# Will this change to a Trainium2 kernel pass its check?

The kernel runs 3 model parts in a row (pythia, gemma, granited) on the 8 cores of one Trainium2 chip. It is written with Tile and Bass and kept as a source tree under src/, which a build step joins into one file. The check builds it, runs it in the instruction-level simulator with the race detector on, and compares the outputs with a reference. The source before the change passes.

## The change

~~~diff
--- a/src/common/rows.py
+++ b/src/common/rows.py
@@ -24,6 +24,11 @@
             nc.gpsimd.tensor_copy(self.select[:, b, ROWS * b : ROWS * (b + 1)], first[:])
     def scatter(self, window, out, parts, key=None):
         window.scatter(out, parts, "R (S i) b f -> S (R i) b f", key)
+    def send_first(self, window, out, parts, key):
+        window.send(lambda rank: [
+            (owner, out[ROWS * rank : ROWS * (rank + 1), 2 * j : 2 * j + 2, :], parts[32 * j + ROWS * owner : 32 * j + ROWS * (owner + 1)])
+            for owner in range(2) for j in range(4)
+        ], 1, out, parts, lambda rank: 0 if rank > 1 else 4 * CORES, key)
     def add_parts(self, ps, received):
         for _ in grouped(self.nc, ps[:], 2, lambda b, j: (self.select[:, b, :], received[:, 2 * j + b, :])):
             pass
--- a/src/gemma/plan.py
+++ b/src/gemma/plan.py
@@ -13,7 +13,7 @@
     "kv_all": area(161.5, 4, "p_out", "g_mid"),
     "x_rows": area(165.5, 2.25, "p_out", "g_mid"),
     "tables": area(167.75, 4, "p_out", "g_mid"),
-    "sums": area(171.75, 2.75, "p_out", "r1e"),
+    "sums": area(171.75, 2.75, "p_out", "r2e"),
     "w_gu0": area(0, 27, "g_attn", "g_mid"),
     "recv_o": area(27, 18, "g_attn", "g_mid"),
     "part_o": area(45, 9, "g_attn", "g_mid"),
@@ -28,31 +28,32 @@
     "q_work": area(193, 4, "g_attn", "g_mid"),
     "junk": area(147.5, 5, "g_attn"),
     "xT_first": area(188.5, 4.5, "p_out", "g_attn"),
-    "small": area(198.5, 8.25, "g_attn", "r1e"),
-    "hid0": area(152.5, 4.5, "g_mid", "r0e"),
-    "hid1": area(157, 4.5, "g_mid", "r1d"),
+    "small": area(198.5, 8.25, "g_attn", "r2e"),
+    "hid0": area(152.5, 4.5, "g_mid", "r1e"),
+    "hid1": area(157, 4.5, "g_mid", "r1e"),
     "w_gu1": area(77.5, 27, "g_up"),
     "w_gu2": area(27, 27, "g_up", "g_rows"),
-    "w_down0": area(0, 10.25, "g_up", "r0c"),
-    "w_down1": area(10.25, 10.25, "g_up", "r0e"),
-    "w_down2": area(104.5, 10.25, "g_up", "r1d"),
-    "w_down3": area(114.75, 10.25, "g_up", "r1d"),
+    "w_down0": area(0, 10.25, "g_up", "r0d"),
+    "w_down1": area(10.25, 10.25, "g_up", "r1b"),
+    "w_down2": area(104.75, 10.25, "g_up", "r1e"),
+    "w_down3": area(115, 10.25, "g_up", "r1e"),
     "recv0": area(82.5, 4.5, "g_down", "r2e"),
     "recv1": area(58.5, 4.5, "g_rows", "r2e"),
-    "recv2": area(63, 4.5, "r0b", "r1e"),
-    "recv3": area(67.5, 4.5, "r0b", "r1e"),
-    "part": area(87, 7, "g_down", "r1e"),
+    "recv2": area(63, 4.5, "r0b", "r2e"),
+    "recv3": area(67.5, 4.5, "r0b", "r2e"),
+    "part": area(87, 5.75, "g_down", "r1e"),
     "o_mine": area(169.5, 2.25, "g_down", "r2e"),
-    "work": area(94, 3.75, "g_down", "r1e"),
-    "y1_3": area(13, 4.5, "r1a", "r2e"),
+    "work": area(92.75, 3.5, "g_down", "r2e"),
+    "first": area(100.25, 4.5, "g_down", "r2e"),
+    "y1_3": area(13, 4.5, "r2a", "r2e"),
     "acc": banks(0, 4, "p_out", "g_up"),
     "turned": banks(4, 2, "p_out", "g_up"),
     "short": banks(6, 2, "p_out", "g_up"),
     "gate": banks(6, 2, "g_up", "g_rows"),
     "up": banks(4, 2, "g_up", "g_rows"),
     "acc_beside": banks(0, 2, "g_down", "r2b"),
-    "turned_beside": banks(2, 1, "g_down", "r2b"),
-    "short_beside": banks(3, 1, "g_down", "r2b"),
+    "turned_beside": banks(2, 1, "g_down", "r2e"),
+    "short_beside": banks(3, 1, "g_down", "r2e"),
 }
 SCRATCH = {
     "junk": {"junk": 1}, "q_work": {"by_cos": 1, "by_sin": 1, "rotated": 4},
@@ -71,7 +72,7 @@
         "h2T0": ("h2T0", [P, NCH // 2, CORES, DS]),
         "h2T1": ("h2T1", [P, NCH // 2, CORES, DS]),
     }, arrivals=3 * NCH, counted=True),
-    "end0": Spec({"recv0": ("recv0", [P, CORES, DS])}, 5, counted=True),
+    "end0": Spec({"recv0": ("recv0", [P, CORES, DS])}, 7, counted=True, wait=True),
     "end1": Spec({"recv1": ("recv1", [P, CORES, DS])}, 6, counted=True),
 }
 
--- a/src/gemma/stage_down.py
+++ b/src/gemma/stage_down.py
@@ -1,16 +1,30 @@
 from src.common.handover import Output
 from src.common.names import ALU, BF16, CORES, F32, P
 from src.common.norms import square_sum
-from src.common.pe import accumulate, copy_in_turn
+from src.common.pe import accumulate, copy_in_turn, grouped
 from src.gemma.config import DS, MJ, NCH, TC
 from src.gemma.oproj import power, row_mean, row_sum
 from src.gemma.stage_up import run_later
+PARTS = 5
+FIRST = 32
+def place_part(L):
+    L.pieces += 1
+    L.exchange.settle_key(("part", L.pieces - PARTS))
+    return L.pieces, L.place("part", [P, 2, DS], BF16, bufs=PARTS)
+def project_first(L, h):
+    if h == 0:
+        L.part["first"] = place_part(L)
+    ps, columns = L.acc([P, DS]), slice(h * DS, (h + 1) * DS)
+    for _ in grouped(L.nc, ps[:], MJ, lambda k, j: (L.hid[0][:, k, 0, 0:FIRST], L.w_down[j][:, k, columns])):
+        pass
+    copy_in_turn(L.nc, h)(L.part["first"][1][:, h, :], ps[:])
+def exchange_first(L):
+    number, part = L.part["first"]
+    L.layout.send_first(L.end0, L.first, part, ("part", number))
 def project_down(L, c, b):
     nc = L.nc
     if b % 2 == 0:
-        L.pieces += 1
-        L.exchange.settle_key(("part", L.pieces - 6))
-        L.part[c, b // 2] = L.pieces, L.place("part", [P, 2, DS], BF16, bufs=6)
+        L.part[c, b // 2] = place_part(L)
     ps = L.acc([P, DS])
     columns = slice(b % 2 * DS, (b % 2 + 1) * DS)
     accumulate(nc, ps[:], [(L.hid[c // 2][:, k, c % 2, :], L.w_down[b // 2][:, k, columns]) for k in range(MJ)])
@@ -18,30 +32,34 @@
 def exchange_piece(L, c, n):
     number, part = L.part[c, n]
     L.layout.scatter(L.end[c], L.t[f"recv{c}"][:, 2 * n : 2 * n + 2, :], part[:], ("part", number))
-def sum_rows(L, c):
+def sum_rows(L, c, received=None):
     nc = L.nc
     L.ps_y2[c] = L.short([P, DS])
-    L.layout.add_parts(L.ps_y2[c], L.t[f"recv{c}"])
+    L.layout.add_parts(L.ps_y2[c], received or L.t[f"recv{c}"])
     L.st_mine[2, c] = L.shelf("work").tile("ss2", [P, 1], F32, bufs=2)
     squares = L.shelf("work").tile("squares", [P, DS], BF16, bufs=2)
     square_sum(nc, squares[:], L.ps_y2[c][:], L.st_mine[2, c][:])
     L.y2[c] = L.shelf("work").tile("y2", [P, DS], F32, bufs=2)
     nc.vector.tensor_tensor(L.y2[c][:], L.ps_y2[c][:], L.gains[:, 2, :], ALU.mult)
-def row_norm(L, c):
+def row_norm(L, c, out=None):
     total = row_sum(L, L.st_mine[2, c])
     r3 = L.shelf("work").tile("r3", [P, 1], F32, bufs=2)
     row_mean(L, r3, total)
     power(L, r3)
-    L.nc.vector.scalar_tensor_tensor(
-        L.o_mine[:, c, :], L.y2[c][:], r3[:], L.x1[:, c, :], ALU.mult, ALU.add
-    )
+    out = out or L.o_mine[:, c, :]
+    L.nc.vector.scalar_tensor_tensor(out, L.y2[c][:], r3[:], L.x1[:, c, :], ALU.mult, ALU.add)
+def sum_first(L):
+    sum_rows(L, 0, L.first)
+def norm_first(L):
+    L.o_first = L.shelf("sums").tile("o_first", [P, DS], BF16)
+    row_norm(L, 0, L.o_first[:])
+def finish_first(L):
+    L.layout.gather(L.end[1], L.y.tile, L.o_first[:])
 def rows_at(L, c):
-    return (L.y.tile, L.t["recv0"], L.t["recv1"], L.t.get("y1_3"))[c]
+    return (L.first, L.t["recv0"], L.t["recv1"], L.t.get("y1_3"))[c]
 def finish(L, c):
-    if c:
-        L.layout.send_to_root(L.end[c - 1 if c < NCH - 1 else NCH], rows_at(L, c)[:], L.o_mine[:, c, :])
-    else:
-        L.layout.gather(L.end[1], rows_at(L, c), L.o_mine[:, c, :])
+    window = (L.end0, L.end0, L.end1, L.end.get(NCH))[c]
+    L.layout.send_to_root(window, rows_at(L, c)[:], L.o_mine[:, c, :])
 def store(L, c):
     tile = rows_at(L, c)
     Output(L, tile).store(slice(c * TC, (c + 1) * TC), tile[:].rearrange("t b f -> t (b f)"))
@@ -49,7 +67,9 @@
     L.beside, L.pieces, L.end = "_beside", 0, {}
     L.o_mine = L.place("o_mine", [P, NCH, DS], BF16)
     L.exchange.settle()
-    L.open_window("end0")
+    L.tile("first", [P, CORES, DS], BF16, "first")
+    L.nc.gpsimd.memset(L.first[:], 0.0)
+    L.open_window("end0", L.first)
     L.end[0] = L.end0
 def open_second(L):
     L.arena.enter("g_rows")
@@ -66,7 +86,8 @@
         step = lambda do: lambda *numbers: do(self.L, *numbers)
         return {
             "D": step(project_down), "X": step(exchange_piece), "S": step(sum_rows), "N": step(row_norm),
-            "F": step(finish), "Y": step(store), "O": step(open_second), "U": step(run_later),
+            "F": step(finish), "Y": step(store), "O": step(open_second), "U": step(run_later), "E": step(project_first),
+            "T": step(exchange_first), "A": step(sum_first), "B": step(norm_first), "C": step(finish_first),
         }
     def place(self, n):
         names = ("y1_3",) if n else ("recv2", "recv3")
--- a/src/granited/attend.py
+++ b/src/granited/attend.py
@@ -69,5 +69,5 @@
             mt[64 * d : 64 * d + 64].rearrange("p t (h n) -> p t h n", h=2),
             a[:, d], b[:, d], op=ALU.add,
         )
-    L.mix = L.gather(f"mix{l}", mt[:].rearrange("p t b -> p (t b)"), "mt")
+    L.mix = L.gather("mix", mt[:].rearrange("p t b -> p (t b)"), "mt")
 
--- a/src/granited/mlp.py
+++ b/src/granited/mlp.py
@@ -34,7 +34,7 @@
     nc.vector.scalar_tensor_tensor(hid[:], ga[:], L.rr, gu[:, 128:256], op0=ALU.mult, op1=ALU.mult)
     ht = L.source("ht", [128, 128], BF16, DMA_ALIGN)
     nc.vector.transpose(ht[:], hid[:].rearrange("p (f t) -> p t f", t=4))
-    L.hid = L.gather_rows(f"hid{l}", ht[:], "ht")
+    L.hid = L.gather_rows("hid", ht[:], "ht")
 def down_proj(L, l):
     hid, y = L.hid, L.psum()
     for t in range(2):
--- a/src/granited/plan.py
+++ b/src/granited/plan.py
@@ -3,11 +3,8 @@
 from src.common.names import CORES, P
 from src.granited.config import B
 AREAS = {
-    "gathered0": area(77.5, 5, "r0b", "r1a"),
-    "gathered1": area(8, 5, "r1a", "r2a"),
-    "gathered2": area(28.5, 3, "r1a", "r2e"),
-    "gathered3": area(144.5, 1, "r1a", "r2e"),
-    "gathered4": area(152.5, 4, "r1a", "r2e"),
+    "gathered0": area(77.5, 5, "r0b", "r2e"),
+    "gathered1": area(152.5, 4, "r2a", "r2e"),
     "table32": area(151.5, 0.75, "g_up", "r2e"),
     "consts": area(72, 5, "g_up", "r2e"),
     "kt": area(127.5, 8.25, "g_down", "r2a"),
@@ -18,17 +15,18 @@
 }
 PAGES = {
     "g_up": {0: "k0 58.5 k1 54 kv 63 q0 67.5 v0 147.5 v1 20.5 o0 161.5 o1 165.5 gu0 174.5 gu1 182.5 gu2 190.5"},
-    "g_down": {0: "q1 77.5 d0 98"},
+    "g_down": {0: "q1 77.5 d0 96.25"},
     "r0a": {0: "gu3 40.5 d1 24.5 d2 136.5 d3 140.5", 1: "k0 48.5"},
     "r0b": {1: "k1 54"},
     "r0c": {1: "kv 147.5 q0 20.5"},
-    "r0d": {1: "q1 161.5 v0 165.5 v1 0 o0 4"},
-    "r0e": {1: "o1 174.5 gu0 182.5 gu1 190.5 gu2 40.5"},
-    "r1a": {1: "gu3 136.5 d0 98 d1 24.5 d2 48.5 d3 54", 2: "k0 178.5"},
-    "r1b": {2: "k1 147.5 kv 20.5 q0 161.5 q1 77.5"},
-    "r1c": {2: "v0 165.5 v1 0"},
+    "r0d": {1: "q1 161.5 v0 165.5"},
+    "r0e": {1: "v1 0 o0 4 o1 174.5 gu0 182.5 gu1 190.5 gu2 40.5"},
+    "r1a": {1: "gu3 136.5 d0 96.25 d1 24.5 d2 48.5 d3 54", 2: "k0 178.5"},
+    "r1b": {2: "k1 147.5 kv 20.5 q0 161.5"},
+    "r1c": {2: "q1 8 v0 165.5 v1 0"},
     "r1d": {2: "o0 4 o1 174.5"},
-    "r1e": {2: "gu0 114.75 gu1 182.5 gu2 190.5 gu3 40.5 d0 136.5 d1 140.5 d2 104.5 d3 156.5"},
+    "r1e": {2: "gu0 182.5 gu1 190.5 gu2 40.5 d0 136.5 d1 140.5"},
+    "r2a": {2: "gu3 115 d2 107 d3 156.5"},
 }
 LAST_USE = {"kv": "a", "q": "a", "v": "b", "o": "c", "gu": "d", "d": "e"}
 def pages(stage):
@@ -40,14 +38,12 @@
         tag = key.rstrip("0123456789")
         last = (f"r{l - 1}e" if l else "g_down") if tag == "k" else f"r{l}{LAST_USE[tag]}"
         AREAS[f"{key}_{l}"] = area(at, 8 if tag == "gu" else 4, stage, last)
-def gathered(*names_of):
-    for n, names in names_of:
-        for name in names.split():
-            shape = [B, CORES, 256] if name == "last" else [P, CORES, 4 * B if name.startswith("hid") else 2 * B]
-            yield name, (f"gathered{n}", shape)
-FIRST = dict(gathered((0, "mix0 xm0 hid0 xa1")))
-REST = dict(gathered((1, "mix1 xm1 hid1 xa2"), (2, "mix2 hid2"), (3, "xm2"), (4, "last")))
+def gathered(n, names):
+    for name in names.split():
+        shape = [B, CORES, 256] if name == "last" else [P, CORES, 4 * B if name == "hid" else 2 * B]
+        yield name, (f"gathered{n}", shape)
 WINDOWS = {
-    "gathers0": Spec(FIRST, len(FIRST) + 8, counted=True), "gathers1": Spec(REST, len(REST) + 1, counted=True)
+    "gathers0": Spec(dict(gathered(0, "mix xm hid xa")), 11 + 8, counted=True),
+    "gathers1": Spec(dict(gathered(1, "last")), 2, counted=True, wait=True),
 }
 
--- a/src/granited/stage_decoder.py
+++ b/src/granited/stage_decoder.py
@@ -8,18 +8,16 @@
 from src.granited.project import alloc_keys, prep_keys, project_kv, project_q
 from src.granited.residual import Residual, first_x
 LN_EXP, TANH = "natural_log_exp_and_others", "exp_and_others"
-INPUT = (
-    "D00 D01 X00 rope D02 D03 X01 D04 D05 X02 D06 D07 X03 keys0 keys1 keys2 keys3 O U1 S0 N0 F0 U2 D10 "
-    "r0a begin first Y0 L5"
-)
+INPUT = "E0 E1 T rope keys0 keys1 keys2 keys3 O U1 A B C U2 r0a begin first L5"
 ORDERS = (
-    "kv q score r0b open0 L1 soft D11 X10 turn mix r0c L2 tanh D20 D21 X20 D30 D31 X30 input out "
-    "r0d L4 D12 D13 X11 D14 D15 X12 gate_up silu r0e L1 D22 D23 D32 D33 D16 down loads_behind L3 exchange_behind "
-    "X21 X31 ahead send D17 X13 next0 next1 next2 next3",
-    "r1a open1 L6 kv q score r1b L4 soft D24 turn mix r1c L2 tanh S1 D25 X22 N1 D34 D35 X32 out r1d L2 D26 D27 X23 "
-    "D36 D37 X33 gate_up exchange_behind F1 silu r1e L8 S2 w2 N2 w12 down ahead send next0 next1 next2 next3 S3 w2 N3",
-    "r2a kv exchange_behind F2 F3 q score r2b soft w4 turn mix tanh w18 r2c out w12 r2d gate_up silu stores_behind "
-    "Y1 Y2 Y3 w10 r2e down",
+    "kv q score r0b open0 L1 soft D00 turn mix r0c L2 tanh D01 X00 D10 D11 X10 D20 D21 X20 input out "
+    "r0d L2 D30 D31 X30 D02 D03 X01 D12 gate_up silu r0e L3 D13 X11 D04 D05 X02 D22 D23 down loads_behind L3 "
+    "exchange_behind X21 ahead send next0 next1 D06 D07 X03 next2 next3",
+    "r1a L6 kv q score r1b L3 soft D32 turn mix r1c L3 tanh D33 X31 D14 D15 X12 S0 D24 N0 out r1d L2 D25 X22 D34 D35 X32 "
+    "D16 gate_up exchange_behind F0 silu r1e L5 D17 X13 D26 D27 X23 D36 S1 D37 X33 N1 down ahead send "
+    "next0 next1 next2 next3 S2 w2 N2",
+    "r2a open1 L3 kv exchange_behind F1 F2 q score r2b soft S3 turn mix tanh N3 w18 r2c out F3 w12 r2d gate_up silu "
+    "stores_behind Y0 Y1 Y2 Y3 w10 r2e down",
 )
 def begin(L, y):
     L.nc.scalar.preload_act_table_set(LN_EXP)
@@ -31,9 +29,9 @@
     L.open_window(f"gathers{n}", *before.place(n))
     before.use(n, getattr(L, f"gathers{n}"))
 def out(L, l):
-    L.x = L.residual.send(f"xm{l}", out_proj(L, l))[:]
+    L.x = L.residual.send("xm", out_proj(L, l))[:]
 def send(L, l):
-    L.x = L.residual.send(f"xa{l + 1}", L.y)[:]
+    L.x = L.residual.send("xa", L.y)[:]
 def ahead(L):
     alloc_keys(L)
     L.nc.scalar.preload_act_table_set(LN_EXP)
~~~

## Review

The change moves the first rows ahead through a new partial exchange, merges the per-layer gather tiles into one per kind (mix, xm, hid, xa), and shifts many areas. Which files under src define Spec, send, open_window, settle_key and gather?

~~~text
$ grep -rnE 'class |def (send|scatter|gather|open_window|settle|settle_key|place|tile|source|gather_rows)\b' src
src/gemma/layer.py:7:class Gemma(Layer):
src/gemma/stage_down.py:59:class Beside:
src/gemma/stage_down.py:71:    def place(self, n):
src/common/handover.py:4:class Output:
src/common/handover.py:8:    def place(cls, layer, area, shape):
src/common/arena.py:10:class Area(NamedTuple):
src/common/arena.py:22:class Arena:
src/common/arena.py:57:    def tile(self, owner, name, shape, dtype, at, bufs):
src/common/arena.py:65:class Places:
src/common/arena.py:68:    def place(self, area, shape, dtype, at=0, bufs=1):
src/common/arena.py:79:class Shelf:
src/common/arena.py:83:    def tile(self, name, shape, dtype, bufs=1, align=32):
src/common/stream.py:6:class Load:
src/common/stream.py:10:class Stream:
src/common/stream.py:31:class Section:
src/common/stream.py:54:class LoadList:
src/common/rows.py:4:class RowLayout:
src/common/rows.py:25:    def scatter(self, window, out, parts, key=None):
src/common/rows.py:32:    def gather(self, window, out, mine):
src/common/consts.py:2:class Consts:
src/common/columns.py:5:class Columns:
src/common/columns.py:34:class Region:
src/common/columns.py:40:    def gather(self):
src/common/columns.py:46:class Chunk:
src/common/columns.py:62:    def scatter(self):
src/common/weights.py:7:class Weight:
src/common/exchange.py:11:class Spec(NamedTuple):
src/common/exchange.py:19:class Exchange:
src/common/exchange.py:28:    def settle(self, left=0):
src/common/exchange.py:31:    def settle_key(self, key):
src/common/exchange.py:39:class Window:
src/common/exchange.py:61:    def gather(self, out, in_, pattern, key=None, **sizes):
src/common/exchange.py:63:    def scatter(self, out, in_, pattern, key=None, **sizes):
src/common/exchange.py:77:    def send(self, moves_of, engines, out, source, arrivals, key=None):
src/common/program.py:6:class Program:
src/common/program.py:25:class Layer(Places):
src/common/program.py:41:    def tile(self, name, shape, dtype, area=None, at=0):
src/common/program.py:46:    def open_window(self, name, *others):
src/build.py:43:class Module:
src/build.py:112:            self.edit(n.lineno, line.index(n.name.encode(), line.index(b"class " if isinstance(n, ast.ClassDef) else b"def ", n.col_offset) + 4), n.name, self.prefix + n.name)
(50 lines in all)
~~~

The lines showed that window.send, scatter, gather and Spec live in src/common/exchange.py; hazards to test are the sender's partition mapping, the arrival counts, and the waits of a shared window. How does exchange.py count arrivals, and what do counted and wait mean?

~~~text
$ cat -n src/common/exchange.py | sed -n '1,80p'
1	from typing import NamedTuple
2	import concourse.bass as bass
3	from concourse.libnrt import PhysicalAddress, get_dma_mask_from_physical, logical_to_physical_core_id
4	from src.common.names import CORES, ENG, GROUP
5	from src.common.order import no_dep
6	GATHER = "R p f -> S p R f"
7	SCATTER = "R p S f -> S p R f"
8	RING = 64
9	IN_FLIGHT = 6
10	DMA_ENGINES = 16
11	class Spec(NamedTuple):
12	    buffers: dict
13	    arrivals: int
14	    counted: bool = False
15	    wait: bool = False
16	    @property
17	    def slots(self):
18	        return self.arrivals + (IN_FLIGHT if self.counted else 0)
19	class Exchange:
20	    def __init__(self, tc):
21	        self.tc, self.nc = tc, tc.nc
22	        self.sent = []
23	        self.seen = []
24	        self.windows = 0
25	    def open(self, name, buffers, slots, counted=False, wait=False):
26	        self.windows += 1
27	        return Window(self, name, buffers, slots, counted, wait)
28	    def settle(self, left=0):
29	        while len(self.sent) > left:
30	            self.wait_sent(0)
31	    def settle_key(self, key):
32	        for i in reversed(range(len(self.sent))):
33	            if self.sent[i][4] == key:
34	                self.wait_sent(i)
35	    def wait_sent(self, i):
36	        window, slot, n, source, _ = self.sent.pop(i)
37	        window.cc.wait_inc(slot, n, acquire_for_writing=[source], block_collective=True)
38	        window.free_sent.append(slot)
39	class Window:
40	    def __init__(self, exchange, name, buffers, slots, counted, wait):
41	        self.exchange, self.counted = exchange, counted
42	        every = [b[:] for b in buffers]
43	        sems = RING if exchange.windows == 1 else slots
44	        self.block = exchange.tc.collective(replica_groups=GROUP, sems=sems, shared_outs=every, stream=name)
45	        self.cc = self.block.__enter__()
46	        self.free, self.free_sent = list(self.cc.sems)[-slots:], []
47	        if wait:
48	            self.cc.wait_entry_barrier(synchronizes=every)
49	            self.close()
50	    def close(self):
51	        if self.block:
52	            self.block.__exit__(None, None, None)
53	            self.block = None
54	    def slot(self):
55	        return self.free.pop(0)
56	    def sent_slot(self):
57	        if not self.counted:
58	            return None
59	        self.exchange.settle(IN_FLIGHT - 1)
60	        return self.free_sent.pop() if self.free_sent else self.slot()
61	    def gather(self, out, in_, pattern, key=None, **sizes):
62	        self._broadcast("repeat", out, in_, pattern, key, sizes)
63	    def scatter(self, out, in_, pattern, key=None, **sizes):
64	        self._broadcast("rearrange", out, in_, pattern, key, sizes)
65	    def _broadcast(self, form, out, in_, pattern, key, sizes):
66	        sent, recv = self.sent_slot(), self.slot()
67	        inc = self.cc.remote_dma_broadcast_einops(
68	            out, in_, remote_sem=recv, local_sem=sent, sizes=sizes or None, **{form: pattern}
69	        )
70	        self.close()
71	        self.exchange.seen.append(self.cc.wait_inc(recv, inc, acquire=[out]).ins)
72	        if self.counted:
73	            n = self.exchange.nc.gpsimd.remote_dma_broadcast_local_sem_inc
74	            self.exchange.sent.append((self, sent, n, in_, key))
75	        else:
76	            self.exchange.seen.append(self.cc.last_trigger.ins)
77	    def send(self, moves_of, engines, out, source, arrivals, key=None):
78	        sent, recv = self.sent_slot(), self.slot()
79	        ends = set()
80	        for arm in self.exchange.tc.SwitchCoreId([ENG.Pool], n=128):
~~~

Area lifetimes decide whether moved tiles collide, a second hazard of the change. How does the arena order reuse of bytes between areas, and does it check overlap?

~~~text
$ cat -n src/common/arena.py | sed -n '1,80p'
1	from itertools import combinations
2	from typing import NamedTuple
3	import concourse.bass as bass
4	from src.common.names import F32, P, size_of
5	KB = 1024
6	SBUF_BYTES = 831 * 256
7	BANK = 2048
8	PSUM_BYTES = 8 * BANK
9	DMA_ALIGN = 256
10	class Area(NamedTuple):
11	    start: int
12	    size: int
13	    first: str
14	    last: str
15	    banks: bool = False
16	    def meets(self, other):
17	        return self.start < other.start + other.size and other.start < self.start + self.size
18	def area(start_kb, size_kb, first, last=None):
19	    return Area(int(start_kb * KB), int(size_kb * KB), first, last or first)
20	def banks(start, count, first, last=None):
21	    return Area(start * BANK, count * BANK, first, last or first, banks=True)
22	class Arena:
23	    def __init__(self, tc, stages, plans):
24	        self.tc, self.order = tc, {stage: n for n, stage in enumerate(stages)}
25	        self.areas = {(owner, name): a for owner, plan in plans.items() for name, a in plan.items()}
26	        self.now, self.stage = 0, stages[0]
27	        self.check()
28	    def check(self):
29	        for who, a in self.areas.items():
30	            assert a.start + a.size <= (PSUM_BYTES if a.banks else SBUF_BYTES), f"area {who} ends too high"
31	        sbuf = {who: a for who, a in self.areas.items() if not a.banks}
32	        for (x, a), (y, b) in combinations(sbuf.items(), 2):
33	            together = self.order[a.first] <= self.order[b.last] and self.order[b.first] <= self.order[a.last]
34	            assert not (together and a.meets(b)), (
35	                f"areas {x} and {y} are live together and share bytes; free then: "
36	                + str(self.free(max(a.first, b.first, key=self.order.get)))
37	            )
38	    def free(self, stage):
39	        n, at, gaps = self.order[stage], 0, []
40	        live = [a for a in self.areas.values() if not a.banks and self.order[a.first] <= n <= self.order[a.last]]
41	        for a in sorted(live) + [Area(SBUF_BYTES, 0, stage, stage)]:
42	            if a.start > at:
43	                gaps.append((at / KB, (a.start - at) / KB))
44	            at = max(at, a.start + a.size)
45	        return gaps
46	    def __enter__(self):
47	        self._sb = self.tc.tile_pool(name="arena", bufs=1)
48	        self._ps = self.tc.tile_pool(name="banks", bufs=1, space=bass.MemoryType.PSUM)
49	        self.sb, self.ps = self._sb.__enter__(), self._ps.__enter__()
50	        return self
51	    def __exit__(self, *args):
52	        self._ps.__exit__(*args)
53	        self._sb.__exit__(*args)
54	    def enter(self, stage):
55	        assert self.order[stage] >= self.now, stage
56	        self.now, self.stage = self.order[stage], stage
57	    def tile(self, owner, name, shape, dtype, at, bufs):
58	        a = self.areas[owner, name]
59	        assert self.order[a.first] <= self.now <= self.order[a.last], f"{owner}'s area {name} is not live"
60	        slot = -(-size_of(shape, dtype) // BANK) * BANK if a.banks else size_of(shape, dtype)
61	        assert at + bufs * slot <= a.size, f"{owner}'s area {name} is too small"
62	        place = f"{owner}_{name}_{at}"
63	        pool = self.ps if a.banks else self.sb
64	        return pool.tile(list(shape), dtype, name=place, tag=place, bufs=bufs, offset=a.start + at)
65	class Places:
66	    def __init__(self, arena, owner):
67	        self.arena, self.owner, self.shelves = arena, owner, {}
68	    def place(self, area, shape, dtype, at=0, bufs=1):
69	        assert at % 32 == 0, (area, at)
70	        return self.arena.tile(self.owner, area, shape, dtype, at, bufs)
71	    def bank(self, area, shape=(P, 512), dtype=F32, n=0):
72	        return self.arena.tile(self.owner, area, shape, dtype, n * BANK, 1)
73	    def ring(self, area, shape, dtype=F32):
74	        return self.arena.tile(self.owner, area, shape, dtype, 0, self.arena.areas[self.owner, area].size // BANK)
75	    def shelf(self, area):
76	        if area not in self.shelves:
77	            self.shelves[area] = Shelf(self, area)
78	        return self.shelves[area]
79	class Shelf:
80	    def __init__(self, places, area):
~~~

The old down stage is needed beside the patch for orders and waits. What does stage_down.py, including Beside and its use function, do?

~~~text
$ cat -n src/gemma/stage_down.py | sed -n '1,80p'
1	from src.common.handover import Output
2	from src.common.names import ALU, BF16, CORES, F32, P
3	from src.common.norms import square_sum
4	from src.common.pe import accumulate, copy_in_turn
5	from src.gemma.config import DS, MJ, NCH, TC
6	from src.gemma.oproj import power, row_mean, row_sum
7	from src.gemma.stage_up import run_later
8	def project_down(L, c, b):
9	    nc = L.nc
10	    if b % 2 == 0:
11	        L.pieces += 1
12	        L.exchange.settle_key(("part", L.pieces - 6))
13	        L.part[c, b // 2] = L.pieces, L.place("part", [P, 2, DS], BF16, bufs=6)
14	    ps = L.acc([P, DS])
15	    columns = slice(b % 2 * DS, (b % 2 + 1) * DS)
16	    accumulate(nc, ps[:], [(L.hid[c // 2][:, k, c % 2, :], L.w_down[b // 2][:, k, columns]) for k in range(MJ)])
17	    copy_in_turn(nc, b)(L.part[c, b // 2][1][:, b % 2, :], ps[:])
18	def exchange_piece(L, c, n):
19	    number, part = L.part[c, n]
20	    L.layout.scatter(L.end[c], L.t[f"recv{c}"][:, 2 * n : 2 * n + 2, :], part[:], ("part", number))
21	def sum_rows(L, c):
22	    nc = L.nc
23	    L.ps_y2[c] = L.short([P, DS])
24	    L.layout.add_parts(L.ps_y2[c], L.t[f"recv{c}"])
25	    L.st_mine[2, c] = L.shelf("work").tile("ss2", [P, 1], F32, bufs=2)
26	    squares = L.shelf("work").tile("squares", [P, DS], BF16, bufs=2)
27	    square_sum(nc, squares[:], L.ps_y2[c][:], L.st_mine[2, c][:])
28	    L.y2[c] = L.shelf("work").tile("y2", [P, DS], F32, bufs=2)
29	    nc.vector.tensor_tensor(L.y2[c][:], L.ps_y2[c][:], L.gains[:, 2, :], ALU.mult)
30	def row_norm(L, c):
31	    total = row_sum(L, L.st_mine[2, c])
32	    r3 = L.shelf("work").tile("r3", [P, 1], F32, bufs=2)
33	    row_mean(L, r3, total)
34	    power(L, r3)
35	    L.nc.vector.scalar_tensor_tensor(
36	        L.o_mine[:, c, :], L.y2[c][:], r3[:], L.x1[:, c, :], ALU.mult, ALU.add
37	    )
38	def rows_at(L, c):
39	    return (L.y.tile, L.t["recv0"], L.t["recv1"], L.t.get("y1_3"))[c]
40	def finish(L, c):
41	    if c:
42	        L.layout.send_to_root(L.end[c - 1 if c < NCH - 1 else NCH], rows_at(L, c)[:], L.o_mine[:, c, :])
43	    else:
44	        L.layout.gather(L.end[1], rows_at(L, c), L.o_mine[:, c, :])
45	def store(L, c):
46	    tile = rows_at(L, c)
47	    Output(L, tile).store(slice(c * TC, (c + 1) * TC), tile[:].rearrange("t b f -> t (b f)"))
48	def begin(L):
49	    L.beside, L.pieces, L.end = "_beside", 0, {}
50	    L.o_mine = L.place("o_mine", [P, NCH, DS], BF16)
51	    L.exchange.settle()
52	    L.open_window("end0")
53	    L.end[0] = L.end0
54	def open_second(L):
55	    L.arena.enter("g_rows")
56	    L.y = Output.place(L, "y1", [P, CORES, DS])
57	    L.open_window("end1", L.y.tile)
58	    L.end[1] = L.end1
59	class Beside:
60	    def __init__(self, L):
61	        self.L = L
62	    @property
63	    def y(self):
64	        return self.L.y
65	    def words(self):
66	        step = lambda do: lambda *numbers: do(self.L, *numbers)
67	        return {
68	            "D": step(project_down), "X": step(exchange_piece), "S": step(sum_rows), "N": step(row_norm),
69	            "F": step(finish), "Y": step(store), "O": step(open_second), "U": step(run_later),
70	        }
71	    def place(self, n):
72	        names = ("y1_3",) if n else ("recv2", "recv3")
73	        return [self.L.tile(name, [P, CORES, DS], BF16, name) for name in names]
74	    def use(self, n, window):
75	        self.L.end.update({4: window} if n else {2: window, 3: window})
~~~

The decoder's order strings and its windows are rewritten by the change. How does stage_decoder.py run those orders, gather names and the beside steps before the change?

~~~text
$ cat -n src/granited/stage_decoder.py | sed -n '1,80p'
1	from src.common.handover import Output
2	from src.common.names import BF16
3	from src.common.order import behind, run_script, see_all
4	from src.common.pe import copy_in_turn, transposes
5	from src.granited.attend import mix, scores, softmax, turn
6	from src.granited.config import B, LAYERS
7	from src.granited.mlp import down_proj, gate_up, gather_hid, out_proj
8	from src.granited.project import alloc_keys, prep_keys, project_kv, project_q
9	from src.granited.residual import Residual, first_x
10	LN_EXP, TANH = "natural_log_exp_and_others", "exp_and_others"
11	INPUT = (
12	    "D00 D01 X00 rope D02 D03 X01 D04 D05 X02 D06 D07 X03 keys0 keys1 keys2 keys3 O U1 S0 N0 F0 U2 D10 "
13	    "r0a begin first Y0 L5"
14	)
15	ORDERS = (
16	    "kv q score r0b open0 L1 soft D11 X10 turn mix r0c L2 tanh D20 D21 X20 D30 D31 X30 input out "
17	    "r0d L4 D12 D13 X11 D14 D15 X12 gate_up silu r0e L1 D22 D23 D32 D33 D16 down loads_behind L3 exchange_behind "
18	    "X21 X31 ahead send D17 X13 next0 next1 next2 next3",
19	    "r1a open1 L6 kv q score r1b L4 soft D24 turn mix r1c L2 tanh S1 D25 X22 N1 D34 D35 X32 out r1d L2 D26 D27 X23 "
20	    "D36 D37 X33 gate_up exchange_behind F1 silu r1e L8 S2 w2 N2 w12 down ahead send next0 next1 next2 next3 S3 w2 N3",
21	    "r2a kv exchange_behind F2 F3 q score r2b soft w4 turn mix tanh w18 r2c out w12 r2d gate_up silu stores_behind "
22	    "Y1 Y2 Y3 w10 r2e down",
23	)
24	def begin(L, y):
25	    L.nc.scalar.preload_act_table_set(LN_EXP)
26	    L.tables.take_x(y)
27	    L.residual = Residual(L)
28	def wait_behind(L, engine, inst):
29	    behind(L.tc, engine.nop().ins, inst.ins, "leave the DMA engines to the gather")
30	def open_window(L, n, before):
31	    L.open_window(f"gathers{n}", *before.place(n))
32	    before.use(n, getattr(L, f"gathers{n}"))
33	def out(L, l):
34	    L.x = L.residual.send(f"xm{l}", out_proj(L, l))[:]
35	def send(L, l):
36	    L.x = L.residual.send(f"xa{l + 1}", L.y)[:]
37	def ahead(L):
38	    alloc_keys(L)
39	    L.nc.scalar.preload_act_table_set(LN_EXP)
40	def run(L, before):
41	    alloc_keys(L)
42	    for l, order in enumerate((INPUT + " " + ORDERS[0], *ORDERS[1:])):
43	        stages = {f"r{l}{part}": (lambda stage: lambda: L.arena.enter(stage))(f"r{l}{part}") for part in "abcde"}
44	        run_script(order, {
45	            **stages, **before.words(), "L": lambda n: L.w.some(n),
46	            "loads_behind": lambda: wait_behind(L, L.nc.sync, L.arrived),
47	            "exchange_behind": lambda: wait_behind(L, L.nc.gpsimd, L.arrived),
48	            "stores_behind": lambda: wait_behind(L, L.nc.sync, L.nc.gpsimd.nop()),
49	            "begin": lambda: begin(L, before.y), "open": lambda n: open_window(L, n, before),
50	            "w": lambda *digits: L.consts.warm_up(L.bank("warming"), int("".join(map(str, digits)))),
51	            "keys": lambda n: prep_keys(L, l, n), "next": lambda n: prep_keys(L, l + 1, n),
52	            "rope": lambda: L.tables.rope(L.psum()), "first": lambda: first_x(L),
53	            "kv": lambda: project_kv(L, l), "q": lambda: project_q(L, l), "score": lambda: scores(L, l),
54	            "soft": lambda: softmax(L, l), "turn": lambda: turn(L, l), "mix": lambda: mix(L, l),
55	            "tanh": lambda: L.nc.scalar.preload_act_table_set(TANH), "input": lambda: L.residual.load(L.tables.x_own),
56	            "out": lambda: out(L, l), "gate_up": lambda: gate_up(L, l), "silu": lambda: gather_hid(L, l),
57	            "ahead": lambda: ahead(L), "down": lambda: down_proj(L, l), "send": lambda: send(L, l),
58	        }, nc=L.nc)
59	    see_all(L.tc, L.nc.sync, [*L.stream.seen, *L.exchange.seen])
60	    finish(L, L.residual.last(L.y))
61	def finish(L, res):
62	    nc = L.nc
63	    o = L.small("osb", [B, 128, 2], BF16)
64	    for t in range(2):
65	        ps = L.ring("products", [B, 128], BF16)
66	        transposes(nc, [(ps[:], res[:, 32 * t : 32 * t + 32])], L.ident[:])
67	        copy_in_turn(nc, t + 1)(o[:, :, t], ps[:])
68	    y = Output(L, L.gather("last", o[:].rearrange("b q t -> b (q t)"), "o"))
69	    y.store(slice(None), y.tile[:].rearrange("b r n -> b (r n)"), by_all=True, queue=nc.scalar)
70	    L.exchange.settle()
~~~

The granited plan holds the weight pages and the gather areas that are moved. What are the complete areas and pages of that plan before the change?

~~~text
$ cat -n src/granited/plan.py | sed -n '1,70p'
1	from src.common.arena import area, banks
2	from src.common.exchange import Spec
3	from src.common.names import CORES, P
4	from src.granited.config import B
5	AREAS = {
6	    "gathered0": area(77.5, 5, "r0b", "r1a"),
7	    "gathered1": area(8, 5, "r1a", "r2a"),
8	    "gathered2": area(28.5, 3, "r1a", "r2e"),
9	    "gathered3": area(144.5, 1, "r1a", "r2e"),
10	    "gathered4": area(152.5, 4, "r1a", "r2e"),
11	    "table32": area(151.5, 0.75, "g_up", "r2e"),
12	    "consts": area(72, 5, "g_up", "r2e"),
13	    "kt": area(127.5, 8.25, "g_down", "r2a"),
14	    "small": area(31.5, 9, "r0a", "r2e"),
15	    "products": banks(4, 4, "g_up", "r2e"),
16	    "keys": banks(4, 4, "g_down", "r2e"),
17	    "warming": banks(0, 1, "r1a", "r2e"),
18	}
19	PAGES = {
20	    "g_up": {0: "k0 58.5 k1 54 kv 63 q0 67.5 v0 147.5 v1 20.5 o0 161.5 o1 165.5 gu0 174.5 gu1 182.5 gu2 190.5"},
21	    "g_down": {0: "q1 77.5 d0 98"},
22	    "r0a": {0: "gu3 40.5 d1 24.5 d2 136.5 d3 140.5", 1: "k0 48.5"},
23	    "r0b": {1: "k1 54"},
24	    "r0c": {1: "kv 147.5 q0 20.5"},
25	    "r0d": {1: "q1 161.5 v0 165.5 v1 0 o0 4"},
26	    "r0e": {1: "o1 174.5 gu0 182.5 gu1 190.5 gu2 40.5"},
27	    "r1a": {1: "gu3 136.5 d0 98 d1 24.5 d2 48.5 d3 54", 2: "k0 178.5"},
28	    "r1b": {2: "k1 147.5 kv 20.5 q0 161.5 q1 77.5"},
29	    "r1c": {2: "v0 165.5 v1 0"},
30	    "r1d": {2: "o0 4 o1 174.5"},
31	    "r1e": {2: "gu0 114.75 gu1 182.5 gu2 190.5 gu3 40.5 d0 136.5 d1 140.5 d2 104.5 d3 156.5"},
32	}
33	LAST_USE = {"kv": "a", "q": "a", "v": "b", "o": "c", "gu": "d", "d": "e"}
34	def pages(stage):
35	    for l, words in PAGES[stage].items():
36	        words = words.split()
37	        yield from ((l, key, float(at)) for key, at in zip(words[::2], words[1::2]))
38	for stage in PAGES:
39	    for l, key, at in pages(stage):
40	        tag = key.rstrip("0123456789")
41	        last = (f"r{l - 1}e" if l else "g_down") if tag == "k" else f"r{l}{LAST_USE[tag]}"
42	        AREAS[f"{key}_{l}"] = area(at, 8 if tag == "gu" else 4, stage, last)
43	def gathered(*names_of):
44	    for n, names in names_of:
45	        for name in names.split():
46	            shape = [B, CORES, 256] if name == "last" else [P, CORES, 4 * B if name.startswith("hid") else 2 * B]
47	            yield name, (f"gathered{n}", shape)
48	FIRST = dict(gathered((0, "mix0 xm0 hid0 xa1")))
49	REST = dict(gathered((1, "mix1 xm1 hid1 xa2"), (2, "mix2 hid2"), (3, "xm2"), (4, "last")))
50	WINDOWS = {
51	    "gathers0": Spec(FIRST, len(FIRST) + 8, counted=True), "gathers1": Spec(REST, len(REST) + 1, counted=True)
52	}
~~~

Hazards to weigh: arrival counts of four windows, cross-core rewriting of shared mix, xm, hid and xa buffers, semaphore ring reuse, the zeroing of first, part ring depth of five, and moved areas. How does send finish?

~~~text
$ cat -n src/common/exchange.py | sed -n '77,125p'
77	    def send(self, moves_of, engines, out, source, arrivals, key=None):
78	        sent, recv = self.sent_slot(), self.slot()
79	        ends = set()
80	        for arm in self.exchange.tc.SwitchCoreId([ENG.Pool], n=128):
81	            rank = arm.logical % CORES
82	            moves = moves_of(rank)
83	            self.cc.remote_dma_fused(transfers_to(arm, moves, recv.sem, engines), local_sem=sent)
84	            ends.add(len(moves) * engines)
85	            if arrivals(rank):
86	                self.cc.wait_inc(recv, arrivals(rank), acquire=[out])
87	        (end,) = ends
88	        self.exchange.sent.append((self, sent, end, source, key))
89	    def to_pair(self, halves, mine, key=None):
90	        self.send(lambda rank: [
91	            (peer, halves[:, rank % 2], mine) for peer in (rank & ~1, rank | 1)
92	        ], DMA_ENGINES // 2, halves, mine, lambda rank: DMA_ENGINES, key)
93	    def take_own(self, out, source, parts, parts_of):
94	        self.send(lambda rank: [(rank, *part) for part in parts_of(rank)], 1, out, source, lambda rank: parts)
95	    def behind_arrival(self, reader):
96	        for signal in self.cc.barrier_signals:
97	            no_dep(self.exchange.tc, reader.ins, signal, "the arrival comes after the entry barrier")
98	def transfers_to(arm, moves, sem, engines):
99	    me = arm.pa.phys
100	    first = arm.logical - arm.logical % CORES
101	    routed = []
102	    for rank, dst, src in moves:
103	        phys = logical_to_physical_core_id(first + rank, arm.node_id_4 & 1, trn_type="TRN2")
104	        routed.append((bin(get_dma_mask_from_physical(me, phys)).count("1"), rank, phys, dst, src))
105	    taken, transfers = 0, []
106	    for _, _, phys, dst, src in sorted(routed, key=lambda r: r[:2]):
107	        free = get_dma_mask_from_physical(me, phys) & ~taken
108	        mask = sum(1 << e for e in [e for e in range(DMA_ENGINES) if free >> e & 1][:engines])
109	        taken |= mask
110	        to = PhysicalAddress.from_phys(phys)
111	        transfers.append(bass.RemoteDMATransfer(
112	            dma_engine_mask=mask, srcs=[src],
113	            dsts=[bass.Dst(dst, rid=to.rid, pnc=to.pnc, write_sem=sem)],
114	        ))
115	    return transfers
~~~

The L words call L.w.some. How does src/common/stream.py issue the loads?

~~~text
$ cat -n src/common/stream.py | sed -n '1,80p'
1	from collections import deque
2	from contextlib import contextmanager
3	from src.common.order import behind
4	LANES = 16
5	PACED = 8
6	class Load:
7	    def __init__(self, key, tiles, moves, pace=0):
8	        self.key, self.moves, self.pace = key, moves, pace
9	        self.tiles = tiles if isinstance(tiles, list) else [tiles]
10	class Stream:
11	    def __init__(self, tc):
12	        self.tc, self.nc = tc, tc.nc
13	        self.ring = deque(tc.alloc_semaphore(f"lane{n}") for n in range(LANES))
14	        self.seen = []
15	    def take(self, n):
16	        lanes = [self.ring[i] for i in range(n)]
17	        self.ring.rotate(-n)
18	        return lanes
19	    @contextmanager
20	    def section(self, name):
21	        done = {}
22	        with self.tc.tile_critical(name=name, done=done) as section:
23	            yield Section(self, done, section)
24	        self.seen.append(section)
25	    def follow(self, owner, loads):
26	        return LoadList(self, owner, loads)
27	    def load(self, queue, out, in_):
28	        self.seen.append(queue.dma_start(out=out, in_=in_).ins)
29	    def hold_section(self, section, inst, why):
30	        behind(self.tc, section, inst.ins, why)
31	class Section:
32	    def __init__(self, stream, done, critical):
33	        self.stream, self.done, self.critical = stream, done, critical
34	        self.count, self.paced, self.turn = {}, None, 0
35	    def issue(self, load):
36	        sp, last = self.stream.nc.sync, {}
37	        if load.pace:
38	            self.paced = self.paced or self.stream.take(PACED)
39	        else:
40	            (lane,) = self.stream.take(1)
41	            if lane in self.count:
42	                sp.wait_ge(lane, self.count[lane])
43	        for out, in_ in load.moves:
44	            if load.pace:
45	                lane = self.paced[self.turn % load.pace]
46	                self.turn += 1
47	            if load.pace and lane in self.count:
48	                sp.wait_ge(lane, self.count[lane])
49	            sp.dma_start(out=out, in_=in_).then_inc(lane, 16)
50	            self.count[lane] = last[lane] = self.count.get(lane, 0) + 16
51	        for lane, count in last.items():
52	            self.done.setdefault((lane, count), []).extend(load.tiles)
53	        return last
54	class LoadList:
55	    def __init__(self, stream, owner, loads):
56	        self.stream, self.owner, self.loads = stream, owner, iter(loads)
57	        self.tiles, self.sections = {}, 0
58	    def issue(self, name, loads):
59	        with self.stream.section(f"{self.owner}_{name}") as section:
60	            for load in loads:
61	                section.issue(load)
62	        self.tiles.update((load.key, load.tiles[0]) for load in loads)
63	        return section.critical
64	    def until(self, key):
65	        loads = []
66	        while not loads or loads[-1].key != key:
67	            loads.append(next(self.loads))
68	        return self.issue(key if isinstance(key, str) else "_".join(map(str, key)), loads)
69	    def some(self, n):
70	        self.sections += 1
71	        return self.issue(f"some{self.sections}", [next(self.loads) for _ in range(n)])
72	    def __getitem__(self, key):
73	        return self.tiles[key]
~~~

The plan and order show D33 traced in r1c while w_down1 ends at r1b and q1_2 of r1c covers 8 to 12 KB against w_down1 from 10.25 KB. The order strings are passed to run_script in src/common/order.py. Does it run words strictly left to right, and how does it parse D33 and stage words?

~~~text
$ cat -n src/common/order.py | sed -n '1,70p'
1	from contextlib import nullcontext
2	from concourse import mybir
3	def run_script(script, table, *args, bulk=iter(()), nc=None):
4	    for word in script.split():
5	        if word.isdigit():
6	            for _ in range(int(word)):
7	                next(bulk, None)
8	            continue
9	        cut = next(n for n in (len(word) - 1, len(word) - 2, len(word)) if word[:n] in table)
10	        name, digits = word[:cut], word[cut:]
11	        numbers = [int(digits)] if digits.startswith("-") else map(int, digits)
12	        with nc.named_scope(word) if nc else nullcontext():
13	            table[name](*args, *numbers)
14	    for _ in bulk:
15	        pass
16	def no_dep(tc, later, earlier, why):
17	    tc.declare_no_dep(later, earlier, reason=why)
18	def behind(tc, later, earlier, why):
19	    tc.add_manual_dep(
20	        later, earlier.name, mybir.DependencyInfo(mybir.DependencyClass.Sync, mybir.DependencyReason.DATA), reason=why
21	    )
22	def see_all(tc, engine, done):
23	    nop = engine.nop()
24	    for ins in done:
25	        behind(tc, nop.ins, ins, "wait here, not at the exit")
~~~

src/common/order.py lines 3 to 15 run words strictly in order, so D33 follows the r1c loads in trace order. How the library treats a read of a placed tile after another tile took its bytes decides between refusal, deadlock and bad read. What do the documentation pages say of pools with an explicit offset whose tiles share bytes?

~~~text
$ grep -rnE 'offset=|share bytes|overlapping tile|released|deadlock' docs
(library or docs, not printed)
~~~

The documentation page 02-tile.md lines 48 to 66 covers offsets. What do they say of a tile whose bytes a later tile writes?

~~~text
$ cat -n docs/trainium-docs/programming-models/02-tile.md | sed -n '44,70p'
(library or docs, not printed)
~~~

Lines 48 to 62 of 02-tile.md say that tiles placed with offset= may overlap and that Tile then delays the first write of a tile until the last use of those written before it on its bytes. They add that the compile ends in a reported deadlock if a single instruction has one tile as its input and a second tile, sharing those bytes, as its output. Does manual_schedule fix the traced order?

~~~text
$ grep -rnE 'manual_schedule.*|trace order|traced order|order (of|in) the trace|Deadlock detected|program order of the trace' docs/trainium-docs/programming-models/02-tile.md
(library or docs, not printed)
~~~

The page 02-tile.md says from line 184 on that inside a manual_schedule region the engines named in engines=, or all of them if none are named, issue as the kernel wrote them, and that Tile goes on adding the waits for the data. A load on the sync queue that waits for D33 on PE is likely no cycle by itself. The shelf sizes of sums, the engine masks and project.py were not read. Does the check show a cycle, a bad read or a pass?

## Verdict

1. The change computes 32 rows first (E, T, A, B, C), delays the other pieces, merges the gather buffers and moves areas.
2. send_first: 4 moves from each of 8 cores give 4 * CORES = 32 arrivals on ranks 0 and 1. The other ranks read zeros from the memset.
3. Slots: end0 takes T, four X and F0, F1 = 7; end1 takes four X, C, F2 = 6; gathers0 takes 11 + 8; gathers1 takes F3 and last = 2. wait=True supplies the entry wait where the first transfer lies in an arm.
4. Part ring: with five slots, each piece settled by D was sent by an earlier X or T.
5. Merged buffers: a next mix likely follows every core's xm, hid and xa, thus the reads. F0 overwrites first only after A, through later pieces.
6. The heaviest risk: w_down1 ends at r1b, but D33 stands in r1c behind L3, which loads q1_2 at 8 to 12 KB over w_down1 from 10.25 KB. The arena compares declared stages and bytes, and checks no read of a tile. For tiles placed with offset=, Tile delays the first write of a tile until the last use of those written before it on its bytes (02-tile.md line 48). The load is issued on the sync queue, and nothing read makes D33 need it, so this likely costs time only.
7. Open: capacity of sums for o_first, DMA masks toward rank 1, and readers in project.py; each is weighed as likely harmless.

Forecast: passes.

## The check

~~~text
tile_stack_pythia_gemma_granited.py: 50 modules, 2498 lines
Relative error of output 0 in the simulator: 3.907e-03
Relative error of output 1 in the simulator: 6.517e-03
Relative error of output 2 in the simulator: 7.707e-03
1 passed
~~~

## What the pass rests on

The check passed, so tracing the q1_2 load before D33 is no fault here. The early rows are read from first on all cores, and on ranks 0 and 1 their bytes come from eight senders. Does the run fail with a race when the announced arrivals of that send are taken away?

In src/common/rows.py, send_first announces 4 * CORES arrivals on ranks 0 and 1 and acquires first. That count holds the matrix reads in sum_first until all eight senders' blocks have landed. With no arrivals announced, exchange.py line 85 skips wait_inc in every arm. The reads in A then have no announced arrivals to wait for and can likely run while remote writes to the same bytes are in flight on ranks 0 and 1. Nothing else in the lines read orders those writes before the reads, so the race detector should report them.

~~~diff
--- a/src/common/rows.py
+++ b/src/common/rows.py
@@ -28,7 +28,7 @@
         window.send(lambda rank: [
             (owner, out[ROWS * rank : ROWS * (rank + 1), 2 * j : 2 * j + 2, :], parts[32 * j + ROWS * owner : 32 * j + ROWS * (owner + 1)])
             for owner in range(2) for j in range(4)
-        ], 1, out, parts, lambda rank: 0 if rank > 1 else 4 * CORES, key)
+        ], 1, out, parts, lambda rank: 0, key)
     def add_parts(self, ps, received):
         for _ in grouped(self.nc, ps[:], 2, lambda b, j: (self.select[:, b, :], received[:, 2 * j + b, :])):
             pass
~~~

The build should succeed. The simulator should stop with a RaceCondition on the tile first, between a remote write and the matrix reads of add_parts, likely on worker 1 or worker 2.

~~~text
tile_stack_pythia_gemma_granited.py: 50 modules, 2498 lines
E   concourse.bass_interp.WorkerRaceCondition: Worker process crashed during simulation: 1 (exit code 1)
E   Worker 1 raised bass_rust.RaceCondition: Multi-core race on gemma_first_0_6428: prior op issued by core 2, current op issued by core 0 (detected on core 0)
E   READ(gemma_first_0_6428) without proper synchronization with prior op WRITE(gemma_first_0_6428) that updates collective_33_88 to 1, but this READ only waited on collective_33_88 >= 0.
E   Prior Instruction I-6535 :  PL RemoteDMAHostgenTriggerAnt wait:S[monotonic_252]>=R[Pool_monotonic_252_cnt] out=[dt.bfloat16@gemma_first_0_6428_set+73728:[[2304, 16], [1, 576]], dt.bfloat16@gemma_first_0_6428_set+74304:[[2304, 16], [1, 576]], dt.bfloat16@gemma_first_0_6428_set+74880:[[2304, 16], [1, 576]], dt.bfloat16@gemma_first_0_6428_set+75456:[[2304, 16], [1, 576]], dt.bfloat16@gemma_first_0_6428_set+73728:[[2304, 16], [1, 576]], dt.bfloat16@gemma_first_0_6428_set+74304:[[2304, 16], [1, 576]], dt.bfloat16@gemma_first_0_6428_set+74880:[[2304, 16], [1, 576]], dt.bfloat16@gemma_first_0_6428_set+75456:[[2304, 16], [1, 576]]] in=[dt.bfloat16@gemma_part_0_6449_set:[[576, 16], [1, 576]], dt.bfloat16@gemma_part_0_6449_set+18432:[[576, 16], [1, 576]], dt.bfloat16@gemma_part_0_6449_set+36864:[[576, 16], [1, 576]], dt.bfloat16@gemma_part_0_6449_set+55296:[[576, 16], [1, 576]], dt.bfloat16@gemma_part_0_6449_set+9216:[[576, 16], [1, 576]], dt.bfloat16@gemma_part_0_6449_set+27648:[[576, 16], [1, 576]], dt.bfloat16@gemma_part_0_6449_set+46080:[[576, 16], [1, 576]], dt.bfloat16@gemma_part_0_6
E   Current Instruction I-6812 :  PE Matmult wait:S[Pool_sequencer_88]>=2 out=[dt.float32@gemma_short_beside_0_6811_set:[[288, 32], [1, 288]]] in=[dt.bfloat16@gemma_first_0_6428_set:[[2304, 128], [1, 288]], dt.bfloat16@gemma_sums_0_1536_set:[[64, 128], [1, 32]]] start_tensor_calc=True stop_tensor_calc=False tile_size=(128, 32) tile_position=(0, 0) ldweights=False  layer=timed_kernel/A
E   Prior WRITE AP: PhysicalAccessPattern(ap=[[2304, 16], [1, 576]], offset=73728, dtype=dt.bfloat16, dynamic_ap_info=None, memref='gemma_first_0_6428', memsetref='gemma_first_0_6428_set', shape_register=None, bass_ap=None)
E   Current READ AP: PhysicalAccessPattern(ap=[[2304, 128], [1, 288]], offset=0, dtype=dt.bfloat16, dynamic_ap_info=None, memref='gemma_first_0_6428', memsetref='gemma_first_0_6428_set', shape_register=None, bass_ap=None)
E   Shadow view of prior WRITE:3275
E   Shadow view of current READ:3311
E   Prior Instruction Traceback:
E     File "test_sim_stack_pythia_gemma_granited.py", line 1161, in test_tile_stack_pythia_gemma_granited
E       _rtest()
E     File "test_sim_stack_pythia_gemma_granited.py", line 867, in test_tile_stack_pythia_gemma_granited
E       _ret = tile_stack_pythia_gemma_granited_kernel(tc, ins, outs)
E     File "src/main.py:15, in tile_stack_pythia_gemma_granited_kernel
E       schedule__run(program)
E     File "src/schedule.py:49, in schedule__run
E       granited_stage_decoder__run(granited, gemma_stage_down__Beside(gemma))
E     File "src/granited/stage_decoder.py:42, in granited_stage_decoder__run
E       common_order__run_script(order, {
E     File "src/common/order.py:13, in common_order__run_script
E       table[name](*args, *numbers)
E     File "src/gemma/stage_down.py:86, in <lambda>
E       step = lambda do: lambda *numbers: do(self.L, *numbers)
E     File "src/gemma/stage_down.py:23, in gemma_stage_down__exchange_first
E       L.layout.send_first(L.end0, L.first, part, ("part", number))
E     File "src/common/rows.py:28, in send_first
E       window.send(lambda rank: [
E     File "src/common/exchange.py:83, in send
E       self.cc.remote_dma_fused(common_exchange__transfers_to(arm, moves, recv.sem, engines), local_sem=sent)
E     File "concourse/tile.py", line 1191, in remote_dma_fused
E     File "concourse/bass.py", line 778, in checked
E   Current Instruction Traceback:
E     File "test_sim_stack_pythia_gemma_granited.py", line 1161, in test_tile_stack_pythia_gemma_granited
E       _rtest()
E     File "test_sim_stack_pythia_gemma_granited.py", line 867, in test_tile_stack_pythia_gemma_granited
E       _ret = tile_stack_pythia_gemma_granited_kernel(tc, ins, outs)
E     File "src/main.py:15, in tile_stack_pythia_gemma_granited_kernel
...
E       for _ in common_pe__grouped(self.nc, ps[:], 2, lambda b, j: (self.select[:, b, :], received[:, 2 * j + b, :])):
E     File "src/common/pe.py:17, in common_pe__grouped
E       nc.tensor.matmul(out[32 * j : 32 * j + 32], lhsT=lhsT, rhs=rhs, start=(i == 0), stop=(i == n - 1))
E   caused by RuntimeError: in instruction I-6812: OpDebugInfo(OpDebugInfoData { op_name: None, tensorizer_id: None, filename: Some("tile_stack_pythia_gemma_granited.py"), lineno: Some(637), bass_funcname: Some("common_pe__grouped"), kernel_name: Some("test_tile_stack_pythia_gemma_granited:timed_kernel/A"), 
1 failed
~~~

## Why

In the changed kernel, send_first in src/common/rows.py announces 4 * CORES arrivals on ranks 0 and 1, and Window.send in src/common/exchange.py passes them to wait_inc with acquire on the tile first. With that count replaced by 0, the build succeeded and the run stopped with a RaceCondition on core 0: a PE matmul of step A read first, which a remote DMA of core 2 had written, and this read had waited on collective_33_88 only for >= 0. This isolates the announcement. The runs do not isolate the memset of first, the wait=True of end0, the five part slots, the merged gather buffers, or D33 traced after the r1c loads. In the versions that passed, Window.send announced the arrivals on the ranks that received; the version that announced none for send_first raced.

Read before the verdict: src/common/exchange.py:1-80, src/common/arena.py:1-80, src/gemma/stage_down.py:1-80, src/granited/stage_decoder.py:1-80, src/granited/plan.py:1-70, src/common/exchange.py:77-125, src/common/stream.py:1-80, src/common/order.py:1-70, docs/trainium-docs/programming-models/02-tile.md:44-70.
